# Will this change to a Trainium2 kernel pass its check?

The kernel runs 3 model parts in a row (whispe, codegen350, persimmon) on the 8 cores of one Trainium2 chip. It is written with Tile and Bass and kept as a source tree under src/, which a build step joins into one file. The check builds it, runs it in the instruction-level simulator with the race detector on, and compares the outputs with a reference. The source before the change passes.

## The change

~~~diff
--- a/src/codegen350/attend.py
+++ b/src/codegen350/attend.py
@@ -1,12 +1,11 @@
 from src.codegen350.config import TOKENS
 from src.common.attention import Attention
 from src.common.types import ALU
-BANKS = {"s": (4, 5), "st": (4, 5), "av": 6, "row": 6}
 def prepare(k):
     for x in "qkv":
         k.take(f"c.{x}")
     k.live["c.p"] = None
-    k.live["c.att"] = Attention(k, "c", TOKENS, True, BANKS)
+    k.live["c.att"] = Attention(k, "c", TOKENS, True)
     k["c.att"].prepare()
 def maxima(k, c, fill):
     a = k["c.att"]
--- a/src/codegen350/down.py
+++ b/src/codegen350/down.py
@@ -1,8 +1,9 @@
+from src.common.banks import PLAN
 from src.common.finish import send_partial
-def run(k, j, bank):
+def run(k, j):
     part = k.take(f"c.part{j}")
     hid, mix, at = k[f"c.hid{j // 2}"], k[f"c.mix{j // 2}"], j % 2
     pairs = [(mix, k["c.wo"])] + [(hid[:, m, :], k["c.wdn"][:, m, :]) for m in range(4)]
-    k.pipeline.run("c_down", [mix, k["c.wo"], hid, k["c.wdn"]], [(bank, pairs, at, part)])
+    k.pipeline.run("c_down", [mix, k["c.wo"], hid, k["c.wdn"]], [(PLAN["c.down"][j], pairs, at, part)])
     send_partial(k, k["e.got"][:, 1024 * j : 1024 * (j + 1)], part[:])
 
--- a/src/codegen350/rotary.py
+++ b/src/codegen350/rotary.py
@@ -1,4 +1,5 @@
 from src.codegen350.config import ROTARY, TILES
+from src.common.banks import PLAN
 from src.common.types import ALU, PARTS
 def load(k):
     angle = k.take("c.angle")
@@ -13,7 +14,7 @@
                 at = slice(head + odd, head + 2 * ROTARY, 2)
                 nc.gpsimd.tensor_copy(out=wide[:, i, :, at], in_=angle[:, i])
     for i, x in enumerate(("cos", "sin")):
-        ps = k.banks.bf16("c_angle", 6 + i, [PARTS, TILES, PARTS])
+        ps = k.banks.bf16("c_angle", PLAN["w.angle"] + i, [PARTS, TILES, PARTS])
         for j in range(TILES):
             nc.tensor.transpose(ps[:, j, :], wide[:, i, j, :], k.consts.ident[:])
         nc.vector.tensor_copy(out=k.take(f"c.{x}")[:], in_=ps[:].rearrange("p a b -> p (a b)"))
--- a/src/common/attention.py
+++ b/src/common/attention.py
@@ -1,10 +1,11 @@
+from src.common.banks import PLAN
 from src.common.types import ACT, ALU, AXIS, BF16, F32, PARTS
 HEAD = 64
 SCALE = 0.125
 CHUNK = 256
 class Attention:
-    def __init__(self, k, tag, tokens, causal, banks):
-        self.k, self.tag, self.tokens, self.causal, self.banks = k, tag, tokens, causal, dict(banks)
+    def __init__(self, k, tag, tokens, causal):
+        self.k, self.tag, self.tokens, self.causal, self.banks = k, tag, tokens, causal, PLAN[f"{tag}.attend"]
         self.q, self.kk, self.v, self.p = (k[f"{tag}.{x}"] for x in "qkvp")
         self.wide = 2 if tokens > 512 else 1
         self.turns = {"s": 0, "st": 0}
--- a/src/common/banks.py
+++ b/src/common/banks.py
@@ -1,6 +1,17 @@
 from src.common.types import BF16, F32, PARTS
 BANK = 2048
 WIDE = 512
+PLAN = {
+    "w.turn": (4, 5, 6, 7), "w.k": 0, "w.q": 2, "w.v": (6, 7),
+    "w.attend": {"s": (0, 2), "st": (4, 5), "av": 6, "row": 7},
+    "w.angle": 6, "w.warm": 5, "p.row": 6,
+    "w.out": (2, 0), "w.turn2": (4, 2),
+    "w.up": (2, 2), "w.down": (2, 4, 0, 2), "w.total": (0, 0), "w.down_trail": (2, 4),
+    "c.turn": 2, "c.project": 3, "c.swap": 3, "c.values": 5, "p.column": 5,
+    "c.up": (0, 2), "c.attend": {"s": (4, 5), "st": (4, 5), "av": 6, "row": 6},
+    "c.down": (4, 2, 0, 2), "c.total": (0, 6),
+    "p.turn": 4, "p.up": 0, "p.down": (4, 6, 0, 2), "p.total": (4, 6),
+}
 class Banks:
     def __init__(self, pool):
         self.pool = pool
--- a/src/common/finish.py
+++ b/src/common/finish.py
@@ -6,14 +6,15 @@
 def send_partial(k, got, part, after=None):
     k.exchange.scatter(got, part, "R (S t) c -> S (R t) c", after)
 def reduce_rows(k, pair, parts, rows, bias, residuals, at=0):
-    nc, sel = k.nc, k.consts.select
-    for n, ps in enumerate(pair):
-        wide, out = slice(512 * n, 512 * (n + 1)), ps[rows, 0, :]
+    nc, sel, last = k.nc, k.consts.select, len(parts) - 1
+    halves = [(slice(512 * n, 512 * (n + 1)), ps[rows, 0, :]) for n, ps in enumerate(pair)]
+    for wide, out in halves:
         add_row(k, out, bias, slice(at + wide.start, at + wide.stop), start=True, stop=False)
         for one in residuals:
             nc.tensor.matmul(out, lhsT=k.consts.ident[:, rows], rhs=one[:, wide], start=False, stop=False)
-        for i, (j, got) in enumerate(parts):
-            nc.tensor.matmul(out, lhsT=sel[:, j, rows], rhs=got[:, wide], start=False, stop=i == len(parts) - 1)
+    for i, (j, got) in enumerate(parts):
+        for wide, out in halves:
+            nc.tensor.matmul(out, lhsT=sel[:, j, rows], rhs=got[:, wide], start=False, stop=i == last)
 def collect(k, box, rows):
     k.exchange.gather(box[:, :, :], rows, "R p c -> S R p c")
 def copy_rows(k, out, pair, rows):
--- a/src/common/kit.py
+++ b/src/common/kit.py
@@ -11,6 +11,7 @@
     stream: object = None
     exchange: object = None
     pipeline: object = None
+    fold: object = None
     consts: object = None
     live: dict = field(default_factory=dict)
     def take(self, name):
--- a/src/persimmon/down.py
+++ b/src/persimmon/down.py
@@ -1,16 +1,15 @@
+from src.common.banks import PLAN
 from src.common.finish import send_partial
 from src.persimmon.config import FIRST_COLUMN, TILES
-BANKS = (4, 6, 0, 2)
 TURNS = [(j, half) for half in range(2) for j in range(TILES)]
-def run(k, turns):
+def run(k):
     jobs = []
-    for turn in turns:
-        j, half = TURNS[turn]
+    for turn, (j, half) in enumerate(TURNS):
         cols = slice(1024 * half, 1024 * (half + 1))
         pairs = [(k[f"p.hid{m // 4}"][:, m % 4, :], k[f"p.wdn{m // 2}"][:, m % 2, cols]) for m in range(8)]
-        jobs.append((BANKS[turn], pairs, j, k.take(f"p.part{turn}")))
+        jobs.append((PLAN["p.down"][turn], pairs, j, k.take(f"p.part{turn}")))
     k.pipeline.run("p_down", [k["p.hid0"], k["p.hid1"], *(k[f"p.wdn{i}"] for i in range(4))], jobs)
-    for turn in turns:
+    for turn in range(len(TURNS)):
         at = FIRST_COLUMN + 1024 * turn
         send_partial(k, k["e.got"][:, at : at + 1024], k[f"p.part{turn}"][:])
 
--- a/src/persimmon/ffn_up.py
+++ b/src/persimmon/ffn_up.py
@@ -1,3 +1,4 @@
+from src.common.banks import PLAN
 from src.common.landing import hidden
 from src.common.params import tall_columns
 from src.common.types import ACT, ALU, PARTS, SLICE
@@ -9,7 +10,7 @@
     nc, z, split = k.nc, hidden(k, "e.h1", 32), "p (s j t) -> p s j t"
     relu, hid = k.take("p.relu"), [k.take(f"p.hid{i}") for i in range(2)]
     for first in range(0, 8, 4):
-        ps = [k.banks.f32("p_up", first // 2 + i) for i in range(2)]
+        ps = [k.banks.f32("p_up", PLAN["p.up"] + first // 2 + i) for i in range(2)]
         at = [ps[i // 2][:, 0, 256 * (i % 2) : 256 * (i % 2 + 1)] for i in range(4)]
         for kb in range(8):
             for i in range(4):
--- a/src/persimmon/finish.py
+++ b/src/persimmon/finish.py
@@ -1,3 +1,4 @@
+from src.common.banks import PLAN
 from src.common.finish import collect, copy_rows, reduce_rows, store
 from src.common.landing import partial
 from src.common.params import row
@@ -6,7 +7,7 @@
     row(k, "p.bdn", k.ins["persimmon_b_down"], group)
 def run(k, half):
     y = k.live.get("p.y") or k.take("p.y")
-    cols, pair = slice(1024 * half, 1024 * (half + 1)), k.banks.pair("p_sum", 4 + 2 * half)
+    cols, pair = slice(1024 * half, 1024 * (half + 1)), k.banks.pair("p_sum", PLAN["p.total"][half])
     parts = [(FIRST + i, partial(k, "e.got", FIRST_COLUMN + 1024 * (TILES * half + i), 1024)) for i in range(TILES)]
     reduce_rows(k, pair, parts, ROWS, "p.bdn", (k["c.y"],), cols.start)
     copy_rows(k, y[:, cols], pair, ROWS)
--- a/src/persimmon/fold.py
+++ b/src/persimmon/fold.py
@@ -30,7 +30,10 @@
             )
         k.live["p.bias"] = k.small.tile([PARTS, BLOCKS], F32, name="p_bias", bufs=1)
         nc.vector.tensor_tensor(out=k["p.bias"][:], in0=ps[:, 0, :BLOCKS], in1=k["p.bup"][:], op=ALU.add)
-def weights(k, fb):
+def weights(k, blocks):
+    for fb in blocks:
+        _weights(k, fb)
+def _weights(k, fb):
     one, two, part = block(k, 0, fb), block(k, 1, fb), k["p.scaled"]
     gains = [k["p.gm32"][:, half, fb : fb + 1] for half in range(HALVES)]
     k.nc.scalar.activation(out=part[:, fb % 2, :], in_=two, func=ACT.Copy, scale=gains[1])
--- a/src/schedule.py
+++ b/src/schedule.py
@@ -8,6 +8,7 @@
 from src.codegen350 import qkv as c_qkv
 from src.codegen350 import rotary as c_rotary
 from src.common import landing
+from src.common.banks import PLAN
 from src.common.norms import EXP_SET
 from src.common.transpose import warm
 from src.persimmon import down as p_down
@@ -50,9 +51,6 @@
     w_attend.prepare(k)
     k.take_rows("w.xl", w.MINE)
     k.consts.late()
-def fold_weights(k, blocks):
-    for fb in blocks:
-        p_fold.weights(k, fb)
 def nothing():
     pass
 def run(k):
@@ -66,89 +64,94 @@
     c_rotary.tables(k)
     p_norm.widen(k)
     w_out.prepare(k)
-    fold = p_fold.Fold(k, 6)
-    warm(k, 5, 3)
-    fold.step(4)
-    w_out.project(k, w.LEAD, 2)
+    k.fold = p_fold.Fold(k, PLAN["p.row"])
+    warm(k, PLAN["w.warm"], 3)
+    k.fold.step(4)
+    first_feed_forward(k)
+    second_layer(k)
+    third_layer(k)
+def first_feed_forward(k):
+    fold, (out_lead, out_trail), (turn_lead, turn_trail) = k.fold, PLAN["w.out"], PLAN["w.turn2"]
+    w_out.project(k, w.LEAD, out_lead)
     fold.step(10)
     w_out.measure(k, w.LEAD)
-    w_out.send(k, w.LEAD, 4, "e.h0", "w.hl0")
+    w_out.send(k, w.LEAD, turn_lead, "e.h0", "w.hl0")
     w_out.keep(k, w.LEAD)
-    w_out.project(k, w.TRAIL, 0)
+    w_out.project(k, w.TRAIL, out_trail)
     fold.step(10)
     w_out.measure(k, w.TRAIL)
-    lead = w_up.start(k, w.LEAD, "e.h0", 2, 2)
+    lead, trail = (w_up.start(k, *x) for x in ((w.LEAD, "e.h0", PLAN["w.up"][0], 2), (w.TRAIL, "e.h1", PLAN["w.up"][1], 4)))
     lead.step(16)
     lead.store()
     lead.step(8)
-    w_out.send(k, w.TRAIL, 2, "e.h1", "w.hl1", shared=False)
+    w_out.send(k, w.TRAIL, turn_trail, "e.h1", "w.hl1", shared=False)
     lead.run()
+    k.stream.run_behind(p_plan.DOWN_LOADS[:2], k["w.arrived0"])
     w_out.keep(k, w.TRAIL)
-    k.take("p.scaled")
-    k.stream.run_behind(p_plan.DOWN_LOADS[:2], k["w.arrived0"])
-    w_down.run(k, LEAD, (0, 2, 4, 0))
+    w_down.run(k, LEAD, PLAN["w.down"])
     for j in LEAD:
         w_down.send(k, j)
-    trail = w_up.start(k, w.TRAIL, "e.h1", 2, 4)
     trail.step(32)
-    fold_weights(k, range(2, 6))
+    k.take("p.scaled")
+    p_fold.weights(k, range(2, 6))
     trail.store()
     k.nc.scalar.preload_act_table_set(EXP_SET)
     k.take_rows("w.y", w.MINE)
-    w_hand.total(k, w.LEAD, LEAD, 0)
+    w_hand.total(k, w.LEAD, LEAD, PLAN["w.total"][0])
     c_norm.norm(k)
-    w_down.run(k, TRAIL, (2, 4))
-    c_norm.send(k, 2)
-    fold_weights(k, (6, 7, 0))
+    w_down.run(k, TRAIL, PLAN["w.down_trail"])
+    c_norm.send(k, PLAN["c.turn"])
+def second_layer(k):
+    fold = k.fold
+    p_fold.weights(k, (6, 7, 0))
     w_hand.store(k, w.LEAD)
     c_attend.prepare(k)
     k.take_rows("c.y", c.MINE.stop)
     fold.step(8)
-    fold.turn(5)
-    warm(k, 5, 2)
-    c_qkv.project(k, 3)
+    fold.turn(PLAN["p.column"])
+    warm(k, PLAN["w.warm"], 2)
+    c_qkv.project(k, PLAN["c.project"])
     k.stream.run_behind(p_plan.DOWN_LOADS[2:], k["c.arrived"])
     for j in TRAIL:
         w_down.send(k, j, k["c.arrived"])
     w_hand.to_rank0(k, w.LEAD)
     w_hand.to_output(k, w.LEAD, LEAD)
-    lead, trail = c_up.start(k, c.LEAD, 0), c_up.start(k, c.TRAIL, 2)
+    lead, trail = (c_up.start(k, rows, bank) for rows, bank in zip((c.LEAD, c.TRAIL), PLAN["c.up"]))
     lead.step(4)
-    c_qkv.turns(k, 3, lambda: lead.step(10))
-    c_qkv.values(k, 5)
+    c_qkv.turns(k, PLAN["c.swap"], lambda: lead.step(10))
+    c_qkv.values(k, PLAN["c.values"])
     c_attend.maxima(k, 1, lambda: lead.step(4))
-    lead.step(32)
-    c_attend.weights(k, 1, lambda: trail.step(6))
+    c_attend.weights(k, 1, lambda: trail.step(3))
     c_attend.values(k, 1)
     trail.step(32)
     lead.store()
     trail.store()
     k.nc.scalar.preload_act_table_set(EXP_SET)
     c_attend.maxima(k, 0, nothing)
-    c_down.run(k, 2, 0)
+    c_down.run(k, 2)
     c_attend.weights(k, 0, nothing)
-    c_down.run(k, 3, 2)
+    c_down.run(k, 3)
     c_attend.values(k, 0)
-    w_hand.total(k, w.TRAIL, TRAIL, 0)
+    w_hand.total(k, w.TRAIL, TRAIL, PLAN["w.total"][1])
     w_hand.store(k, w.TRAIL)
-    c_down.run(k, 0, 4)
-    fold_weights(k, (1,))
+    c_down.run(k, 0)
+    p_fold.weights(k, (1,))
     w_hand.to_rank0(k, w.TRAIL)
-    c_hand.total(k, c.LEAD, C_LEAD, 0)
+    c_hand.total(k, c.LEAD, C_LEAD, PLAN["c.total"][0])
+def third_layer(k):
     p_norm.norm(k)
-    c_down.run(k, 1, 2)
-    p_norm.send(k, 4)
+    c_down.run(k, 1)
+    p_norm.send(k, PLAN["p.turn"])
     c_hand.store(k, c.LEAD)
     c_hand.to_rank0(k, c.LEAD)
     p_up.run(k)
-    c_hand.total(k, c.TRAIL, C_TRAIL, 6)
+    c_hand.total(k, c.TRAIL, C_TRAIL, PLAN["c.total"][1])
     c_hand.store(k, c.TRAIL)
     c_hand.to_rank0(k, c.TRAIL)
     w_hand.to_output(k, w.TRAIL, TRAIL, k["p.arrived"])
     c_hand.to_output(k, c.LEAD, C_LEAD, k["p.arrived"])
     c_hand.to_output(k, c.TRAIL, C_TRAIL)
-    p_down.run(k, range(3))
-    p_finish.run(k, 0)
-    p_down.run(k, range(3, 4))
-    p_finish.run(k, 1)
+    p_down.run(k)
+    for half in range(2):
+        p_finish.run(k, half)
 
--- a/src/whispe/attend.py
+++ b/src/whispe/attend.py
@@ -1,14 +1,14 @@
 from src.common.attention import Attention
+from src.common.banks import PLAN
 from src.common.landing import mixed
 from src.common.types import ALU
 from src.whispe import qkv
 from src.whispe.config import LEAD, TOKENS, TRAIL
-BANKS = {"s": (0, 2), "st": (4, 5), "av": 6, "row": 7}
 def prepare(k):
     for x in "qkv":
         k.take(f"w.{x}")
     k.take("w.p")
-    k.live["w.att"] = Attention(k, "w", TOKENS, False, BANKS)
+    k.live["w.att"] = Attention(k, "w", TOKENS, False)
     k["w.att"].prepare()
 def owners(k, c):
     lead = c < 2
@@ -44,7 +44,7 @@
         elif kind == "s":
             a.scores(2 * c + n // 2, n % 2)
         elif kind == "v":
-            qkv.values(k, n, 7 if n == 1 else 6)
+            qkv.values(k, n, PLAN["w.v"][n == 1])
         elif kind == "m":
             a.max_row(c)
         elif kind == "f":
--- a/src/whispe/norm_in.py
+++ b/src/whispe/norm_in.py
@@ -1,3 +1,4 @@
+from src.common.banks import PLAN
 from src.common.norms import CHUNK, gain_bias, inverse_deviation, moments_act, moments_dve, shift_scale
 from src.common.params import columns
 from src.common.transpose import BLOCKS, turn, warm
@@ -25,7 +26,7 @@
         shift_scale(k, x, x, mv, rstd, i, ALL)
 def turn_block(k, half, fb, engine):
     x, h, cols = k["w.x"], k["w.h"], slice(half * HALF, (half + 1) * HALF)
-    ps = k.banks.f32("w_turn", 4 + fb % 4)
+    ps = k.banks.f32("w_turn", PLAN["w.turn"][fb % 4])
     for i in range(3):
         turn(k, ps[:, 0, i * PARTS : (i + 1) * PARTS], x[:, 3 * half + i, :], ALL, fb)
     gain_bias(k, h[:, fb, cols], ps[:, 0, :HALF], k["w.ga"][:, fb : fb + 1], k["w.ba"][:, fb : fb + 1], engine)
@@ -40,7 +41,7 @@
 def run(k, then):
     k.take("w.h")
     k.take("w.junk")
-    warm(k, 0, 34)
+    warm(k, PLAN["w.k"], 34)
     first, mv0 = measure(k, 0)
     apply(k, first, mv0, inverse_deviation(k, mv0, ALL))
     second, mv1 = measure(k, 1)
--- a/src/whispe/qkv.py
+++ b/src/whispe/qkv.py
@@ -1,3 +1,4 @@
+from src.common.banks import PLAN
 from src.common.params import add_row, row, tall_columns
 from src.common.types import ACT, ALU, PARTS
 HALF = 384
@@ -10,9 +11,9 @@
         self.k, self.ps = k, {}
     def step(self, half, kb):
         k, cols = self.k, slice(half * HALF, (half + 1) * HALF)
-        for i, x in enumerate("kq"):
+        for x in "kq":
             if kb == 0:
-                self.ps[x] = k.banks.f32(f"w_{x}", half + 2 * i)
+                self.ps[x] = k.banks.f32(f"w_{x}", PLAN[f"w.{x}"] + half)
             ps = self.ps[x][:, 0, :HALF]
             k.nc.tensor.matmul(ps, lhsT=k[f"w.w{x}"][:, kb, :], rhs=k["w.h"][:, kb, cols], start=kb == 0, stop=kb == 7)
             if kb == 7:
~~~

## Review

The diff centralises PSUM bank numbers in a PLAN, changes several of them, and reorders w_up, c_up, p.scaled and p_down calls. What does the unchanged src/schedule.py order from line 80 to its end, for comparison with the moved w_up.start, p.scaled take and c_up steps?

~~~text
$ cat -n src/schedule.py | sed -n '80,156p'
80	    lead = w_up.start(k, w.LEAD, "e.h0", 2, 2)
81	    lead.step(16)
82	    lead.store()
83	    lead.step(8)
84	    w_out.send(k, w.TRAIL, 2, "e.h1", "w.hl1", shared=False)
85	    lead.run()
86	    w_out.keep(k, w.TRAIL)
87	    k.take("p.scaled")
88	    k.stream.run_behind(p_plan.DOWN_LOADS[:2], k["w.arrived0"])
89	    w_down.run(k, LEAD, (0, 2, 4, 0))
90	    for j in LEAD:
91	        w_down.send(k, j)
92	    trail = w_up.start(k, w.TRAIL, "e.h1", 2, 4)
93	    trail.step(32)
94	    fold_weights(k, range(2, 6))
95	    trail.store()
96	    k.nc.scalar.preload_act_table_set(EXP_SET)
97	    k.take_rows("w.y", w.MINE)
98	    w_hand.total(k, w.LEAD, LEAD, 0)
99	    c_norm.norm(k)
100	    w_down.run(k, TRAIL, (2, 4))
101	    c_norm.send(k, 2)
102	    fold_weights(k, (6, 7, 0))
103	    w_hand.store(k, w.LEAD)
104	    c_attend.prepare(k)
105	    k.take_rows("c.y", c.MINE.stop)
106	    fold.step(8)
107	    fold.turn(5)
108	    warm(k, 5, 2)
109	    c_qkv.project(k, 3)
110	    k.stream.run_behind(p_plan.DOWN_LOADS[2:], k["c.arrived"])
111	    for j in TRAIL:
112	        w_down.send(k, j, k["c.arrived"])
113	    w_hand.to_rank0(k, w.LEAD)
114	    w_hand.to_output(k, w.LEAD, LEAD)
115	    lead, trail = c_up.start(k, c.LEAD, 0), c_up.start(k, c.TRAIL, 2)
116	    lead.step(4)
117	    c_qkv.turns(k, 3, lambda: lead.step(10))
118	    c_qkv.values(k, 5)
119	    c_attend.maxima(k, 1, lambda: lead.step(4))
120	    lead.step(32)
121	    c_attend.weights(k, 1, lambda: trail.step(6))
122	    c_attend.values(k, 1)
123	    trail.step(32)
124	    lead.store()
125	    trail.store()
126	    k.nc.scalar.preload_act_table_set(EXP_SET)
127	    c_attend.maxima(k, 0, nothing)
128	    c_down.run(k, 2, 0)
129	    c_attend.weights(k, 0, nothing)
130	    c_down.run(k, 3, 2)
131	    c_attend.values(k, 0)
132	    w_hand.total(k, w.TRAIL, TRAIL, 0)
133	    w_hand.store(k, w.TRAIL)
134	    c_down.run(k, 0, 4)
135	    fold_weights(k, (1,))
136	    w_hand.to_rank0(k, w.TRAIL)
137	    c_hand.total(k, c.LEAD, C_LEAD, 0)
138	    p_norm.norm(k)
139	    c_down.run(k, 1, 2)
140	    p_norm.send(k, 4)
141	    c_hand.store(k, c.LEAD)
142	    c_hand.to_rank0(k, c.LEAD)
143	    p_up.run(k)
144	    c_hand.total(k, c.TRAIL, C_TRAIL, 6)
145	    c_hand.store(k, c.TRAIL)
146	    c_hand.to_rank0(k, c.TRAIL)
147	    w_hand.to_output(k, w.TRAIL, TRAIL, k["p.arrived"])
148	    c_hand.to_output(k, c.LEAD, C_LEAD, k["p.arrived"])
149	    c_hand.to_output(k, c.TRAIL, C_TRAIL)
150	    p_down.run(k, range(3))
151	    p_finish.run(k, 0)
152	    p_down.run(k, range(3, 4))
153	    p_finish.run(k, 1)
~~~

The order is known; the tile life of the moved objects is not. Which files are in src/, so that the moved code can be opened?

~~~text
$ wc -l src/*
    1 src/NAME
  206 src/build.py
   30 src/codegen350/attend.py
    7 src/codegen350/config.py
    7 src/codegen350/down.py
   12 src/codegen350/ffn_up.py
   15 src/codegen350/hand_over.py
   13 src/codegen350/norm_in.py
   42 src/codegen350/plan.py
   31 src/codegen350/qkv.py
   28 src/codegen350/rotary.py
   42 src/common/arena.py
   85 src/common/attention.py
   13 src/common/banks.py
   40 src/common/consts.py
   21 src/common/exchange.py
   41 src/common/ffn.py
   29 src/common/finish.py
   30 src/common/kit.py
   25 src/common/landing.py
   53 src/common/norms.py
    4 src/common/order.py
   26 src/common/params.py
   33 src/common/pipeline.py
   37 src/common/stream.py
   18 src/common/transpose.py
   11 src/common/types.py
   33 src/main.py
    7 src/persimmon/config.py
   15 src/persimmon/down.py
   24 src/persimmon/ffn_up.py
   14 src/persimmon/finish.py
   37 src/persimmon/fold.py
   17 src/persimmon/norm_in.py
   28 src/persimmon/plan.py
  153 src/schedule.py
   53 src/whispe/attend.py
    6 src/whispe/config.py
    6 src/whispe/ffn_down.py
   17 src/whispe/ffn_up.py
   16 src/whispe/hand_over.py
   51 src/whispe/norm_in.py
   34 src/whispe/out_proj.py
   43 src/whispe/plan.py
   37 src/whispe/qkv.py
 1491 total
~~~

The old order starts the w_up trail at line 92, after w_down; the changed order starts it beside the lead. Does src/common/ffn.py take the banks at start, or at the first step?

~~~text
$ cat -n src/common/ffn.py | sed -n '1,41p'
1	from src.common.types import ALU, PARTS, SLICE
2	def scale_block(k, h, kb, gain, bias):
3	    at = h[:, :, kb, :]
4	    return k.nc.vector.tensor_scalar(
5	        out=at, in0=at, scalar1=gain[:, kb : kb + 1], scalar2=bias[:, kb : kb + 1], op0=ALU.mult, op1=ALU.add
6	    )
7	class Up:
8	    def __init__(self, k, name, h, w, hid, bank, group, emit, before=None):
9	        self.k, self.name, self.h, self.w, self.hid = k, name, h, w, hid
10	        self.bank, self.group, self.emit, self.before = bank, group, emit, before
11	        self.ready, self.products = [], self._products()
12	    def _products(self):
13	        k, h, n, group = self.k, self.h, 8 * self.h.shape[3], self.group
14	        per = 512 // n
15	        blocks = h.shape[2]
16	        for first in range(0, self.hid.shape[1], group):
17	            ps = [k.banks.f32(f"{self.name}{i}", self.bank + first // per + i) for i in range(group // per)]
18	            at = [ps[i // per][:, 0, n * (i % per) : n * (i % per + 1)] for i in range(group)]
19	            for kb in range(blocks):
20	                if self.before and first == 0:
21	                    self.before(kb)
22	                for i, m in enumerate(range(first, first + group)):
23	                    k.nc.tensor.matmul(
24	                        at[i], lhsT=self.w[:, kb, PARTS * m : PARTS * (m + 1)], rhs=h[:, :, kb, :],
25	                        start=kb == 0 and i % per == 0, stop=kb == blocks - 1, skip_group_check=per > 1,
26	                    )
27	                    if kb == blocks - 1 and i % per == per - 1:
28	                        self.ready += [(m - d, at[i - d]) for d in reversed(range(per))]
29	                    yield
30	    def step(self, count):
31	        for _ in range(count):
32	            next(self.products, None)
33	    def store(self):
34	        split = "p (s j t) -> p s j t"
35	        while self.ready:
36	            m, pre = self.ready.pop(0)
37	            self.emit(m, self.hid[:, m, :].rearrange("p (j s t) -> p s j t", s=8, t=SLICE), pre.rearrange(split, s=8, t=SLICE))
38	    def run(self):
39	        for _ in self.products:
40	            self.store()
41	        self.store()
~~~

The taking of tiles at start is not known. What does w_up.start itself take, and with which arguments does it call the shared code?

~~~text
$ cat -n src/whispe/ffn_up.py | sed -n '1,17p'
1	from src.common.ffn import Up, scale_block
2	from src.common.landing import hidden
3	from src.common.params import tall_columns
4	from src.common.types import ACT
5	from src.whispe.config import HIDDEN
6	def load(k):
7	    tall_columns(k, "w.bup", k.ins["whispe_b_up"], HIDDEN // 128)
8	def start(k, rows, landing, bank, group):
9	    if "w.hid" not in k.live:
10	        k.take("w.hid")
11	    h = hidden(k, landing, rows.stop - rows.start)
12	    def emit(m, out, pre):
13	        k.nc.scalar.activation(out=out, in_=pre, func=ACT.Gelu_apprx_tanh, bias=k["w.bup"][:, m : m + 1])
14	    def before(kb):
15	        k.live[f"w.arrived{rows.start}"] = scale_block(k, h, kb, k["w.gm"], k["w.bm"])
16	    positions = k["w.hid"][:, :, 8 * rows.start : 8 * rows.stop]
17	    return Up(k, "w_up", h, k["w.wup"], positions, bank, group, emit, before)
~~~

Up holds a generator, which takes banks only while it is stepped, so starting the trail early takes no bank. Start calls hidden(k, landing, ...) eagerly, now before w_out.send of the trail. Does hidden make a new tile or handle that the send must precede?

~~~text
$ cat -n src/common/landing.py | sed -n '1,25p'
1	from src.common.arena import Buffer
2	from src.common.types import BF16
3	BUFFERS = [
4	    Buffer("e.mix", (128, 768), BF16, "start", "end"),
5	    Buffer("e.h0", (128, 4096), BF16, "start", "end"),
6	    Buffer("e.h1", (128, 2048), BF16, "start", "end"),
7	    Buffer("e.got", (128, 6144), BF16, "start", "end"),
8	]
9	BOXES = {
10	    "e.w0": (8, 64, 1024), "e.w64": (8, 32, 1024), "e.c32": (8, 32, 1024), "e.c0": (8, 32, 1024),
11	    "e.p0": (8, 32, 1024), "e.p1": (8, 32, 1024),
12	}
13	SENDS = 30
14	def allocate(k):
15	    for b in BUFFERS:
16	        k.take(b.name)
17	    for name, shape in BOXES.items():
18	        k.live[name] = k.nc.dram_tensor(name.replace(".", "_"), list(shape), BF16, addr_space="Shared")
19	    return [k[b.name][:] for b in BUFFERS] + [k[name][:, :, :] for name in BOXES]
20	def mixed(k, lo, hi):
21	    return k["e.mix"][:, 8 * lo : 8 * hi].rearrange("p (r c) -> p r c", r=8)
22	def hidden(k, name, rows):
23	    return k[name][:, : 64 * rows].rearrange("p (r b c) -> p r b c", r=8, b=8)
24	def partial(k, name, at, width):
25	    return k[name][:, at : at + width]
~~~

The w_down and p_down calls pass jobs to the pipeline; the changed p_down passes four jobs at once. How does src/common/pipeline.py order jobs, banks and emitted copies?

~~~text
$ cat -n src/common/pipeline.py | sed -n '1,33p'
1	from src.common.types import PARTS
2	RING = 3
3	class Pipeline:
4	    def __init__(self, kit):
5	        self.kit, self.count = kit, 0
6	        names = ("full", "dve", "act")
7	        self.sets = [[kit.tc.alloc_semaphore(f"pipe{i}_{x}") for x in names] for i in range(RING)]
8	    def run(self, name, operands, jobs):
9	        k, nc = self.kit, self.kit.nc
10	        full, dve, act = self.sets[self.count % RING]
11	        self.count += 1
12	        done, pairs_at, last_use = {(full, 2 * len(jobs)): operands}, {}, {}
13	        with k.tc.tile_critical(name=name, done=done):
14	            for turn, (bank, pairs, j, out) in enumerate(jobs):
15	                pair = pairs_at.get(bank) or k.banks.pair(name, bank)
16	                pairs_at[bank] = pair
17	                done[(dve, turn + 1)], done[(act, turn + 1)] = [pair[0], out], [pair[1], out]
18	                for n, ps in enumerate(pair):
19	                    if bank in last_use:
20	                        nc.tensor.wait_ge((dve, act)[n], last_use[bank])
21	                    self.fill(ps[:, 0, :], pairs, j, n).then_inc(full, 1)
22	                nc.vector.wait_ge(full, 2 * turn + 1)
23	                nc.vector.tensor_copy(out=out[:, :512], in_=pair[0][:, 0, :]).then_inc(dve, 1)
24	                nc.scalar.wait_ge(full, 2 * turn + 2)
25	                nc.scalar.copy(out=out[:, 512:], in_=pair[1][:, 0, :]).then_inc(act, 1)
26	                last_use[bank] = turn + 1
27	    def fill(self, ps, pairs, j, n):
28	        for i, (left, right) in enumerate(pairs):
29	            mm = self.kit.nc.tensor.matmul(
30	                ps, lhsT=left[:, PARTS * j : PARTS * (j + 1)], rhs=right[:, 512 * n : 512 * (n + 1)],
31	                start=i == 0, stop=i == len(pairs) - 1,
32	            )
33	        return mm
~~~

The second layer changes how many c_up products stand between attention steps. How often do c_attend.maxima and c_attend.weights call the filler for chunk 1 in src/codegen350/attend.py?

~~~text
$ cat -n src/codegen350/attend.py | sed -n '1,30p'
1	from src.codegen350.config import TOKENS
2	from src.common.attention import Attention
3	from src.common.types import ALU
4	BANKS = {"s": (4, 5), "st": (4, 5), "av": 6, "row": 6}
5	def prepare(k):
6	    for x in "qkv":
7	        k.take(f"c.{x}")
8	    k.live["c.p"] = None
9	    k.live["c.att"] = Attention(k, "c", TOKENS, True, BANKS)
10	    k["c.att"].prepare()
11	def maxima(k, c, fill):
12	    a = k["c.att"]
13	    k.take(f"c.mix{c}")
14	    a.p = k["c.p"] or k.take("c.p")
15	    for i in (2 * c, 2 * c + 1):
16	        for h in range(2):
17	            a.scores(i, h)
18	        fill()
19	    a.max_row(c)
20	    fill()
21	def weights(k, c, fill):
22	    for pair in range(c + 1):
23	        for h in range(2):
24	            k["c.att"].weights(c, h, pair)
25	            fill()
26	def values(k, c):
27	    def emit(h, mixed, rec):
28	        out = k[f"c.mix{c}"][64 * h : 64 * h + 64, :]
29	        k.nc.vector.tensor_tensor(out=out, in0=mixed, in1=rec, op=ALU.mult)
30	    k["c.att"].values(c, emit)
~~~

The filler steps products of c_up. Which group does one Up object get in src/codegen350/ffn_up.py?

~~~text
$ cat -n src/codegen350/ffn_up.py | sed -n '1,12p'
1	from src.codegen350.config import HIDDEN
2	from src.common.ffn import Up
3	from src.common.landing import hidden
4	from src.common.params import tall_columns
5	from src.common.types import ACT
6	def load(k):
7	    tall_columns(k, "c.bup", k.ins["codegen350_b_up"], HIDDEN // 128)
8	def start(k, rows, bank):
9	    def emit(m, out, pre):
10	        k.nc.scalar.activation(out=out, in_=pre, func=ACT.Gelu_apprx_tanh, bias=k["c.bup"][:, m : m + 1])
11	    positions = k.take(f"c.hid{rows.start // 32}")
12	    return Up(k, "c_up", hidden(k, "e.h0", 64)[:, :, :, rows], k["c.wup"], positions, bank, 4, emit)
~~~

The codegen qkv turns call the filler lead.step(10), which counts toward the same lead. How many times do turns call it?

~~~text
$ cat -n src/codegen350/qkv.py | sed -n '1,31p'
1	from src.codegen350.config import TILES
2	from src.codegen350.rotary import turn
3	from src.common.ffn import scale_block
4	from src.common.landing import hidden
5	from src.common.types import PARTS, SLICE
6	def project(k, bank):
7	    nc, h, raw = k.nc, hidden(k, "e.h0", 64), k.take("c.raw")
8	    k.take("c.turn")
9	    ps = [k.banks.f32(f"c_{x}", bank + i) for i, x in enumerate("qkv")]
10	    for kb in range(8):
11	        k.live["c.arrived"] = scale_block(k, h, kb, k["c.ga"], k["c.ba"])
12	        for i, x in enumerate("qkv"):
13	            nc.tensor.matmul(ps[i][:, 0, :], lhsT=k[f"c.w{x}"][:, kb, :], rhs=h[:, :, kb, :], start=kb == 0, stop=kb == 7)
14	    for i, x in enumerate("qkv"):
15	        own = raw[:, i, :].rearrange("p (j s t) -> p s j t", s=8, t=SLICE)
16	        got = ps[i][:, 0, :].rearrange("p (s j t) -> p s j t", s=8, t=SLICE)
17	        if x == "k":
18	            nc.vector.tensor_copy(out=own, in_=got)
19	        else:
20	            nc.scalar.copy(out=own, in_=got)
21	def turns(k, bank, between):
22	    raw, scratch = k["c.raw"], k["c.turn"]
23	    for i, x in enumerate("qk"):
24	        turn(k, raw[:, i, :], (scratch[:, 2 * i, :], scratch[:, 2 * i + 1, :]), k[f"c.{x}"], bank + i)
25	        between()
26	def values(k, bank):
27	    nc, vt, v = k.nc, k.banks.bf16("c_vt", bank, [PARTS, TILES, PARTS]), k["c.v"]
28	    for j in range(TILES):
29	        nc.tensor.transpose(vt[:, j, :], k["c.raw"][:, 2, PARTS * j : PARTS * (j + 1)], k.consts.ident[:])
30	    nc.scalar.copy(out=v[:, 0, :, :64], in_=vt[:, :, :64])
31	    nc.scalar.copy(out=v[:, 1, :, 64:], in_=vt[:, :, 64:])
~~~

The lead c_up still gets 4 + 2*10 + 3*4 = 36 steps before the removed call, against 8 blocks times its hidden tiles. The w_down list now uses bank 2 at turns 0 and 3. Does src/whispe/ffn_down.py use the bank list by position or by block number?

~~~text
$ grep -rnE . src/whispe/ffn_down.py
1:from src.common.finish import send_partial
2:def run(k, tiles, banks):
3:    pairs = [(k["w.hid"][:, m, :], k["w.wdn"][:, m, :]) for m in range(4)]
4:    k.pipeline.run("w_down", [k["w.hid"], k["w.wdn"]], [(bank, pairs, j, k.take(f"w.part{j}")) for bank, j in zip(banks, tiles)])
5:def send(k, j, after=None):
6:    send_partial(k, k["e.got"][:, 1024 * j : 1024 * (j + 1)], k[f"w.part{j}"][:], after)
~~~

w_down takes banks by position. Which shape has c.hid in src/codegen350/plan.py, to fix the number of c_up products?

~~~text
$ grep -rnE 'Buffer\(' src/codegen350/plan.py
10:    Buffer("c.wq", (128, 8, 128), BF16, "start", "c.qkv"),
11:    Buffer("c.wk", (128, 8, 128), BF16, "start", "c.qkv"),
12:    Buffer("c.wv", (128, 8, 128), BF16, "start", "c.qkv"),
13:    Buffer("c.wo", (128, 1024), BF16, "start", "c.late"),
14:    Buffer("c.wup", (128, 8, 512), BF16, "start", "c.late"),
15:    Buffer("c.wdn", (128, 4, 1024), BF16, "start", "c.late"),
16:    Buffer("c.cos", (128, 512), BF16, "start", "c.qkv"),
17:    Buffer("c.sin", (128, 512), BF16, "start", "c.qkv"),
20:    Buffer("c.angle", (128, 2, 4, 16), BF16, "start", "w.attend"),
21:    Buffer("c.wide", (128, 2, 4, 128), BF16, "w.attend", "w.attend"),
22:    Buffer("c.z", (64, 1024), BF16, "c.norm", "c.norm"),
23:    Buffer("c.hl", (128, 8, 64), BF16, "c.norm", "c.attend"),
24:    Buffer("c.raw", (128, 3, 512), BF16, "c.qkv", "c.qkv"),
25:    Buffer("c.turn", (128, 4, 512), BF16, "c.qkv", "c.qkv"),
26:    Buffer("c.q", (128, 2, 512), BF16, "w.late", "c.late"),
27:    Buffer("c.k", (128, 2, 512), BF16, "w.late", "c.late"),
28:    Buffer("c.v", (128, 2, 4, 128), BF16, "w.late", "c.late"),
29:    Buffer("c.p", (128, 2, 2, 4, 256), BF16, "c.attend", "c.late"),
30:    *(Buffer(f"c.mix{i}", (128, 256), BF16, "c.attend", "c.late") for i in range(2)),
31:    *(Buffer(f"c.hid{i}", (128, 4, 256), BF16, "c.attend", "c.late") for i in range(2)),
32:    *(Buffer(f"c.part{j}", (128, 1024), BF16, "c.down", "c.late") for j in range(4)),
33:    Buffer("c.y", (128, 1024), BF16, "w.late", "p.finish"),
~~~

What are FIRST_COLUMN, FIRST and TILES, and the row ranges, in the three config files, which fix the e.got columns?

~~~text
$ grep -rnE '^(FIRST|FIRST_COLUMN|TILES|LEAD|TRAIL|MINE|ROWS|HIDDEN|TOKENS|COLUMN)|def (total|to_output|to_rank0|store)|e\.got|reduce_rows|scheduler|tile_pool|priority|tile_wait|TileContext|get_.*prior' src
src/schedule.py:32:LEAD, TRAIL = range(4), range(4, 6)
src/common/params.py:2:ROWS = {
src/common/params.py:5:ROWS_SHAPE = (65, 2048)
src/common/landing.py:7:    Buffer("e.got", (128, 6144), BF16, "start", "end"),
src/common/finish.py:8:def reduce_rows(k, pair, parts, rows, bias, residuals, at=0):
src/common/finish.py:22:def store(k, box, out, first, tiles, after=None, last=False):
src/common/ffn.py:33:    def store(self):
src/whispe/ffn_down.py:6:    send_partial(k, k["e.got"][:, 1024 * j : 1024 * (j + 1)], k[f"w.part{j}"][:], after)
src/whispe/config.py:1:TOKENS = 768
src/whispe/config.py:2:TILES = TOKENS // 128
src/whispe/config.py:3:HIDDEN = 512
src/whispe/config.py:4:LEAD = slice(0, 64)
src/whispe/config.py:5:TRAIL = slice(64, 96)
src/whispe/config.py:6:MINE = 96
src/whispe/hand_over.py:1:from src.common.finish import collect, copy_rows, reduce_rows
src/whispe/hand_over.py:7:def total(k, rows, tiles, bank):
src/whispe/hand_over.py:9:    parts = [(j, partial(k, "e.got", 1024 * j, 1024)) for j in tiles]
src/whispe/hand_over.py:10:    reduce_rows(k, pair, parts, rows, "w.bdn", (k["w.hi"], k["w.lo"]))
src/whispe/hand_over.py:11:def store(k, rows):
src/whispe/hand_over.py:13:def to_rank0(k, rows):
src/whispe/hand_over.py:15:def to_output(k, rows, tiles, after=None):
src/whispe/qkv.py:20:    def store(self, x, cols, ps):
src/persimmon/down.py:15:        send_partial(k, k["e.got"][:, at : at + 1024], k[f"p.part{turn}"][:])
src/persimmon/config.py:1:TOKENS = 256
src/persimmon/config.py:2:TILES = TOKENS // 128
src/persimmon/config.py:3:FIRST = 2
src/persimmon/config.py:5:HIDDEN = 1024
src/persimmon/config.py:6:FIRST_COLUMN = 2048
src/persimmon/config.py:7:ROWS = slice(32, 64)
src/persimmon/finish.py:1:from src.common.finish import collect, copy_rows, reduce_rows, store
src/persimmon/finish.py:10:    parts = [(FIRST + i, partial(k, "e.got", FIRST_COLUMN + 1024 * (TILES * half + i), 1024)) for i in range(TILES)]
src/persimmon/finish.py:11:    reduce_rows(k, pair, parts, ROWS, "p.bdn", (k["c.y"],), cols.start)
src/codegen350/down.py:7:    send_partial(k, k["e.got"][:, 1024 * j : 1024 * (j + 1)], part[:])
src/codegen350/config.py:1:TOKENS = 512
src/codegen350/config.py:2:TILES = TOKENS // 128
src/codegen350/config.py:3:MINE = slice(0, 64)
src/codegen350/config.py:4:LEAD = slice(32, 64)
src/codegen350/config.py:5:TRAIL = slice(0, 32)
src/codegen350/config.py:6:HIDDEN = 512
src/codegen350/hand_over.py:1:from src.common.finish import collect, copy_rows, reduce_rows
(45 lines in all)
~~~

FIRST_COLUMN is 2048. The changed p_down sends turn 3 into e.got columns 5120 to 6144 before p_finish half 0. The cross-core order of the e.got reads stays partly open.

## Verdict

1. The change moves bank numbers into PLAN, rotates the w_down banks, starts the Whispe trail Up early, moves the p.scaled take, trims c_up steps, interleaves reduce_rows and merges p_down.
2. Early start: Up holds a generator (ffn.py 12 to 29), so the trail's banks are taken at its first step; hidden is only a view (landing.py 22).
3. w_down banks (2, 4, 0, 2): pipeline.py 19 to 26 makes turn 3 wait for the copies of turn 0 on bank 2. w_out.keep is still traced before.
4. c_up lead: 4 + 2*10 + 3*4 = 36 steps cover 8 blocks * 4 = 32 products without lead.step(32). The trail ends with step(32).
5. reduce_rows fills two separate banks, each with its own start and stop.
6. p_down uses four distinct pairs with done counts to 8; p_finish follows on banks 4 and 6.
7. Weightiest: turn 3 goes earlier into e.got 5120 to 6144, last read by the w trail total. It follows arrival of e.h1, as turns 0 to 2 did, but the cross-core order was not read fully; open, likely harmless.

Forecast: passes.

## The check

~~~text
tile_stack_whispe_codegen350_persimmon.py: 43 modules, 1353 lines
Relative error of output 0 in the simulator: 3.462e-03
Relative error of output 1 in the simulator: 4.902e-03
Relative error of output 2 in the simulator: 5.746e-03
1 passed
~~~

## What the pass rests on

The changed kernel passes, with relative errors from 3.462e-03 to 5.746e-03; the pass does not show which wait matters. The choice is the wait of lines 19 and 20 in src/common/pipeline.py, since PLAN gives bank 2 to turns 0 and 3 of w_down. Does the race detector report a write of that bank without the wait?

In src/common/pipeline.py lines 19 and 20 make the tensor engine wait for the vector and scalar copies of an earlier turn before it refills the same bank pair. With w_down banks (2, 4, 0, 2), turn 3 refills banks 2 and 3, which turn 0 filled. Between the instructions of a critical body Tile itself adds no waits, and turns 1 and 2 use other banks. Without the wait no semaphore orders the copies of turn 0 before the matmuls of turn 3, so the race detector should report a data race in PSUM.

~~~diff
--- a/src/common/pipeline.py
+++ b/src/common/pipeline.py
@@ -16,8 +16,6 @@
                 pairs_at[bank] = pair
                 done[(dve, turn + 1)], done[(act, turn + 1)] = [pair[0], out], [pair[1], out]
                 for n, ps in enumerate(pair):
-                    if bank in last_use:
-                        nc.tensor.wait_ge((dve, act)[n], last_use[bank])
                     self.fill(ps[:, 0, :], pairs, j, n).then_inc(full, 1)
                 nc.vector.wait_ge(full, 2 * turn + 1)
                 nc.vector.tensor_copy(out=out[:, :512], in_=pair[0][:, 0, :]).then_inc(dve, 1)
~~~

Data race: the race detector should name a matmul of w_down turn 3 on bank 2 or 3 against the vector or scalar copy of turn 0. The build itself likely succeeds.

~~~text
tile_stack_whispe_codegen350_persimmon.py: 43 modules, 1351 lines
E   concourse.bass_interp.WorkerRaceCondition: Worker process crashed during simulation: 1 (exit code 1), 2 (exit code 1), 3 (exit code 1), 4 (exit code 1), 5 (exit code 1), 6 (exit code 1), 7 (exit code 1), 8 (exit code 1)
E   Worker 1 raised bass_rust.PsumBankConflict: PSUM bank conflict (core 0): PE WRITE(w_down0_997) and the earlier DVE READ(w_down0_997) both use PSUM bank 2, partitions 0-31, and nothing orders them: the earlier instruction is DVE instruction #88 and engine PE is only synchronized with DVE instructions through #87. Two engines may not access one 2048-byte PSUM bank within the same 32-partition quadrant at the same time, reads included and whether or not their bytes overlap (here partitions 0-127 on DVE and 0-127 on PE): the bank is one single-ported RAM per partition and the hardware does not arbitrate. On trn2 the NEFF runs to completion and NRT reports TRAINIUM_NC_ERROR_TYPE_PSUM_COLLISION (NRT_EXEC_COMPLETED_WITH_ERR, code 1004), a colliding read can return corrupted data and a colliding Activation or DVE write is mostly dropped; measured for every pairing of a PE write, an Activation read or write and a DVE read or write in one block, clean across quadrants and across banks. Order the two with a semaphore wait, or put them on different banks. (neuron-cc's scheduler fences such p
E   Prior Instruction I-1008 : DVE TensorCopy wait:S[DVE_88]>=84 out=[dt.bfloat16@w_part0_991_set:[[1024, 128], [1, 512]]] in=[dt.float32@w_down0_997_set:[[512, 128], [1, 512]]]  update:S[pipe0_dve]++1 layer=timed_kernel
E   Current Instruction I-1039 :  PE Matmult out=[dt.float32@w_down0_997_set:[[512, 128], [1, 512]]] in=[dt.bfloat16@w_wdn_179_set:[[4096, 128], [1, 512]], dt.bfloat16@w_hid_915_set+384:[[3072, 128], [1, 128]]] start_tensor_calc=True stop_tensor_calc=False tile_size=(128, 128) tile_position=(0, 0)  layer=timed_kernel
E   Prior READ AP: PhysicalAccessPattern(ap=[[512, 128], [1, 512]], offset=0, dtype=dt.float32, dynamic_ap_info=None, memref='w_down0_997', memsetref='w_down0_997_set', shape_register=None, bass_ap=None)
E   Current WRITE AP: PhysicalAccessPattern(ap=[[512, 128], [1, 512]], offset=0, dtype=dt.float32, dynamic_ap_info=None, memref='w_down0_997', memsetref='w_down0_997_set', shape_register=None, bass_ap=None)
E   Prior Instruction Traceback:
E     File "test_sim_stack_whispe_codegen350_persimmon.py", line 1161, in test_tile_stack_whispe_codegen350_persimmon
E       _rtest()
E     File "test_sim_stack_whispe_codegen350_persimmon.py", line 867, in test_tile_stack_whispe_codegen350_persimmon
E       _ret = tile_stack_whispe_codegen350_persimmon_kernel(tc, ins, outs)
E     File "src/main.py:33, in tile_stack_whispe_codegen350_persimmon_kernel
E       schedule__run(k)
E     File "src/schedule.py:70, in schedule__run
E       schedule__first_feed_forward(k)
E     File "src/schedule.py:91, in schedule__first_feed_forward
E       whispe_ffn_down__run(k, schedule__LEAD, common_banks__PLAN["w.down"])
E     File "src/whispe/ffn_down.py:4, in whispe_ffn_down__run
E       k.pipeline.run("w_down", [k["w.hid"], k["w.wdn"]], [(bank, pairs, j, k.take(f"w.part{j}")) for bank, j in zip(banks, tiles)])
E     File "src/common/pipeline.py:21, in run
E       nc.vector.tensor_copy(out=out[:, :512], in_=pair[0][:, 0, :]).then_inc(dve, 1)
E   Current Instruction Traceback:
E     File "test_sim_stack_whispe_codegen350_persimmon.py", line 1161, in test_tile_stack_whispe_codegen350_persimmon
E       _rtest()
E     File "test_sim_stack_whispe_codegen350_persimmon.py", line 867, in test_tile_stack_whispe_codegen350_persimmon
E       _ret = tile_stack_whispe_codegen350_persimmon_kernel(tc, ins, outs)
E     File "src/main.py:33, in tile_stack_whispe_codegen350_persimmon_kernel
E       schedule__run(k)
E     File "src/schedule.py:70, in schedule__run
E       schedule__first_feed_forward(k)
E     File "src/schedule.py:91, in schedule__first_feed_forward
E       whispe_ffn_down__run(k, schedule__LEAD, common_banks__PLAN["w.down"])
E     File "src/whispe/ffn_down.py:4, in whispe_ffn_down__run
E       k.pipeline.run("w_down", [k["w.hid"], k["w.wdn"]], [(bank, pairs, j, k.take(f"w.part{j}")) for bank, j in zip(banks, tiles)])
E     File "src/common/pipeline.py:19, in run
E       self.fill(ps[:, 0, :], pairs, j, n).then_inc(full, 1)
E     File "src/common/pipeline.py:27, in fill
E       mm = self.kit.nc.tensor.matmul(
E   (The other workers' errors are in this exception's `raised`, and on stderr.)
1 failed
~~~

## Why

The changed PLAN gives the first w_down call the banks 2, 4, 0, 2, so turn 3 refills the pair that turn 0 filled. In src/common/pipeline.py, lines 19 and 20 make the tensor engine wait on the dve and act semaphores for the copies of the pair's previous turn. With these lines the changed kernel passed; without them, worker 1 raised PsumBankConflict on PSUM bank 2, between a matmul and the earlier vector copy into w_part0. The forecast had named a data race. The runs do not isolate the early start of the Whispe trail, the later take of p.scaled, the interleaved reduce_rows or the merged p_down.

In these runs, the w_down call whose first and last turns share a bank pair held with the waits on the earlier copies and failed without them.

Read before the verdict: src/schedule.py:80-156, src/common/ffn.py:1-41, src/whispe/ffn_up.py:1-17, src/common/landing.py:1-25, src/common/pipeline.py:1-33, src/codegen350/attend.py:1-30, src/codegen350/ffn_up.py:1-12, src/codegen350/qkv.py:1-31.
